# Will this change to a Trainium2 kernel pass its check?

The kernel runs 3 model parts in a row (ast, sdxl, stablelm) on the 8 cores of one Trainium2 chip. It is written with Tile and Bass and kept as a source tree under src/, which a build step joins into one file. The check builds it, runs it in the instruction-level simulator with the race detector on, and compares the outputs with a reference. The source before the change passes.

## The change

~~~diff
--- a/src/ast/config.py
+++ b/src/ast/config.py
@@ -1,9 +1,10 @@
-from src.common.shapes import CORES, PART
+from src.common.quad import AXES, FOUR
+from src.common.shapes import PART
 LAYERS = 2
 WIDTH = 768
 COLS = WIDTH // PART
 WHOLE = 1
-HIDDEN = 3072 // CORES // PART
+HIDDEN = 3072 // FOUR // PART
 WARM, WARM_UP, WARM_OUT, WARM_NORM, WARM_SUM = (12, 0), 13, 6, 8, 8
 GATHER_WAVES = 3
 EPS = "eps5"
@@ -16,8 +17,8 @@
     "ast_b_k": (None, PAIR),
     "ast_w_v": (None, None, PAIR),
     "ast_b_v": (None, PAIR),
-    "ast_w_up": (None, None, ALL),
-    "ast_b_up": (None, ALL),
-    "ast_w_down": (None, ALL, None),
+    "ast_w_up": (None, None, AXES),
+    "ast_b_up": (None, AXES),
+    "ast_w_down": (None, AXES, None),
 }
 
--- a/src/ast/mlp.py
+++ b/src/ast/mlp.py
@@ -3,19 +3,19 @@
 from src.common import mlp
 from src.common.banks import Banks
 from src.common.follow import Follow
-from src.common.gathered import Gathered
+from src.common.quad import Quad
 from src.common.products import Job
 from src.common.section import Section
 from src.common.shapes import PART
 from src.common.shares import Shares
 def follow(env, i, cols):
-    columns = Gathered(env, f"a{i}.2", cfg.COLS, cfg.GATHER_WAVES)
+    columns = Quad(env, f"a{i}.2", cfg.COLS, cfg.GATHER_WAVES)
     at = i * cfg.COLS
     return Follow(env, env.tile("a.x")[:], env.tile(f"a{i}.n2")[:], "work1", cfg.EPS, columns.mine, columns.size, lambda k: cols.col("g_m", at + k), lambda k: cols.col("b_m", at + k))
 def gather(env, i):
-    Gathered(env, f"a{i}.2", cfg.COLS, cfg.GATHER_WAVES).send()
+    Quad(env, f"a{i}.2", cfg.COLS, cfg.GATHER_WAVES).send()
 def forward(env, i, cols):
-    source, shares = Gathered(env, f"a{i}.2", cfg.COLS, cfg.GATHER_WAVES), Shares(env, f"a{i}", WAVES)
+    source, shares = Quad(env, f"a{i}.2", cfg.COLS, cfg.GATHER_WAVES), Shares(env, f"a{i}", WAVES)
     weight = env.tile(f"a{i}.wup")
     with Section(env, f"a{i}_mlp") as s:
         banks = Banks(env)
@@ -23,8 +23,7 @@
         hidden = mlp.Hidden(s, banks, env.tile(f"a{i}.hid"))
         jobs = []
         for m in range(cfg.HIDDEN):
-            bank = mlp.PAIRS[m]
-            jobs.append(Job(weight, slice(m * PART, (m + 1) * PART), bank, hidden.gelu(m, bank, cols.col("b_up", i * cfg.HIDDEN + m))))
+            jobs.append(Job(weight, slice(m * PART, (m + 1) * PART), m, hidden.gelu(m, m, cols.col("b_up", i * cfg.HIDDEN + m))))
         mlp.up(s, banks, source, cfg.COLS, jobs)
         mlp.down(s, banks, hidden, env.tile(f"a{i}.wdown"), cfg.HIDDEN, shares, cfg.HIDDEN)
 def send(env, i):
--- a/src/ast/plan.py
+++ b/src/ast/plan.py
@@ -1,5 +1,5 @@
 from src.ast import config as cfg
-from src.common import columns, gathered, shares
+from src.common import columns, gathered, quad, shares
 from src.common.arena import Buffer
 from src.common.heads import HALF
 from src.common.shapes import BF16, CORES, F32, HEAD, PART, SHARD
@@ -23,8 +23,8 @@
         Buffer(f"{a}.mf", [HEAD, CORES, 2, HALF], BF16, f"{a}.qkv", f"{a}.out"),
         Buffer(f"{a}.ms", [HEAD, CORES, HALF], BF16, f"{a}.qkv", f"{a}.out"),
         Buffer(f"{a}.n2", [SHARD, cfg.WIDTH], BF16, f"{a}.out", f"{a}.mnorm"),
-        *gathered.buffers(f"{a}.2", cfg.COLS, cfg.GATHER_WAVES, SHARD, f"{a}.out", f"{a}.up", f"{a}.qkv"),
-        Buffer(f"{a}.hid", [PART, cfg.HIDDEN, CORES * SHARD], BF16, f"{a}.up", f"{a}.up"),
+        *quad.buffers(f"{a}.2", cfg.COLS, cfg.GATHER_WAVES, f"{a}.out", f"{a}.up", f"{a}.qkv"),
+        Buffer(f"{a}.hid", [PART, cfg.HIDDEN, quad.TOKENS], BF16, f"{a}.up", f"{a}.up"),
         *shares.buffers(a, WAVES, f"{a}.mnorm", f"{a}.sum"),
     ]
 def buffers():
--- a/src/common/exchange.py
+++ b/src/common/exchange.py
@@ -2,6 +2,7 @@
 from concourse.libnrt import CoreAddress, get_dma_mask_from_physical, logical_to_physical_core_id
 from src.common.shapes import CORES
 EVERYONE = [list(range(CORES))]
+PEERS = {1: 0x000F, 2: 0x03F0, 3: 0xFC00}
 class Exchange:
     def __init__(self, env):
         self.env, self.last, self.sent = env, None, 0
@@ -19,6 +20,20 @@
         self.send([[pair] for pair in pairs], "repeat", "R p f -> S p R f")
     def swap(self, waves, settle=False):
         self.send(waves, "rearrange", "R p S f -> S p R f", settle)
+    def among_four(self, waves):
+        tc, targets = self.env.tc, [dst[:, 1:, :] for dst, _ in waves]
+        self.sent += 1
+        with tc.collective(replica_groups=EVERYONE, shared_outs=targets, sems=len(waves), stream=("four", self.sent)) as group:
+            for arm in tc.SwitchCoreId([mybir.EngineType.Pool]):
+                here = arm.logical - arm.logical % CORES
+                for arrived, (dst, source) in zip(group.sems, waves):
+                    for k, engines in PEERS.items():
+                        there = logical_to_physical_core_id(here + (arm.logical % CORES ^ k), arm.node_id_4)
+                        assert engines & get_dma_mask_from_physical(arm.pa.phys, there) == engines
+                        core = CoreAddress.from_physical(there)
+                        group.remote_dma(dst[:, k, :], source(k), remote_sem=arrived, pid=core.pnc, routing_id=core.rid, dma_engine_mask=engines)
+            for arrived, target in zip(group.sems, targets):
+                self.last = group.wait_inc(arrived, sum(engines.bit_count() for engines in PEERS.values()), acquire=[target])
     def on_first(self, work):
         for arm in self.env.tc.SwitchCoreId([mybir.EngineType.SP]):
             if arm.logical % CORES == 0:
--- a/src/common/mlp.py
+++ b/src/common/mlp.py
@@ -1,43 +1,42 @@
 from src.common import products
-from src.common.products import Job, pair, wide
+from src.common.products import Job
+from src.common.quad import FOUR, TOKENS
 from src.common.shapes import ACT, ALU, PART, SHARD
-PAIRS = (0, 2, 4, 6)
+BANKS = 8
 class Hidden:
     def __init__(self, s, banks, tile):
         self.s, self.env, self.banks, self.tile, self.ready = s, s.env, banks, tile, {}
     def block(self, m):
-        return wide(self.tile[:, m, :])
+        return self.tile[:, m, :]
     def gelu(self, m, bank, bias):
         def done(made):
-            token = self.s.do("act", self.env.nc.scalar.activation, self.block(m), pair(self.banks, bank, slice(0, PART)), ACT.Gelu_apprx_tanh, bias=bias, needs=(made,))
+            token = self.s.do("act", self.env.nc.scalar.activation, self.block(m), self.banks.flat(bank)[:, :TOKENS], ACT.Gelu_apprx_tanh, bias=bias, needs=(made,))
             self.ready[m] = (token,)
-            self.banks.release(bank, 2, token)
+            self.banks.release(bank, 1, token)
         return done
     def gate(self, m, bank, bias):
         def done(made):
             here, nc = self.block(m), self.env.nc
             needs = (made, *self.ready[m])
-            token = self.s.do("dve", nc.vector.scalar_tensor_tensor, out=here, in0=pair(self.banks, bank, slice(0, PART)), scalar=bias, in1=here, op0=ALU.add, op1=ALU.mult, needs=needs)
+            token = self.s.do("dve", nc.vector.scalar_tensor_tensor, out=here, in0=self.banks.flat(bank)[:, :TOKENS], scalar=bias, in1=here, op0=ALU.add, op1=ALU.mult, needs=needs)
             self.ready[m] = (token,)
-            self.banks.release(bank, 2, token)
+            self.banks.release(bank, 1, token)
         return done
 def up(s, banks, source, depth, jobs):
-    for first in range(0, len(jobs), len(PAIRS)):
+    for first in range(0, len(jobs), BANKS):
         rounds = [range(depth)] if first else source.rounds()
-        products.run(s, banks, source.group, jobs[first : first + len(PAIRS)], rounds, begun=None if first else s.env.stream.signal)
+        products.run(s, banks, source.tokens, jobs[first : first + BANKS], rounds, begun=None if first else s.env.stream.signal, pieces=1)
 def down(s, banks, hidden, weight, depth, shares, turn):
     env = s.env
     env.nc.scalar.preload_act_table_set(SOFTMAX_TABLE)
-    def moving(k, i):
-        return hidden.tile[:, k, i * products.PIECE : (i + 1) * products.PIECE]
     for c in range(sum(shares.waves)):
-        bank = PAIRS[(turn + c) % len(PAIRS)]
-        dst = shares.part(c).rearrange("p (i s) t -> p i s t", i=2)
-        def done(made, bank=bank, dst=dst, c=c):
-            src = pair(banks, bank, slice(0, PART)).rearrange("p i (s t) -> p i s t", t=SHARD)
+        bank = (turn + c) % BANKS
+        def done(made, bank=bank, c=c):
+            src = banks.flat(bank)[:, :TOKENS].rearrange("p (s t) -> p s t", t=SHARD)
             engine, copy = (("dve", env.nc.vector.tensor_copy), ("act", env.nc.scalar.copy))[c % 2]
-            token = s.do(engine, copy, dst, src, needs=(made,))
-            banks.release(bank, 2, token)
-        products.run(s, banks, moving, [Job(weight, slice(c * PART, (c + 1) * PART), bank, done)], [range(depth)], lambda k: hidden.ready[k])
+            banks.release(bank, 1, s.do(engine, copy, shares.part(c), src, needs=(made,)))
+        job = Job(weight, slice(c * PART, (c + 1) * PART), bank, done)
+        products.run(s, banks, lambda k, _: hidden.block(k), [job], [range(depth)], lambda k: hidden.ready[k], pieces=1)
 SOFTMAX_TABLE = "natural_log_exp_and_others"
+assert TOKENS == FOUR * SHARD
 
--- a/src/common/products.py
+++ b/src/common/products.py
@@ -6,16 +6,16 @@
     def __init__(self, weight, cols, bank, done):
         self.weight, self.cols, self.bank, self.done = weight, cols, bank, done
         self.rows = cols.stop - cols.start
-def run(s, banks, moving, jobs, rounds, ready=lambda k: (), beside=iter(()), begun=None):
+def run(s, banks, moving, jobs, rounds, ready=lambda k: (), beside=iter(()), begun=None, pieces=2):
     for part in rounds:
         last = part is rounds[-1]
         for job in jobs:
-            for i in (0, 1):
+            for i in range(pieces):
                 out = banks.flat(job.bank + i)[: job.rows, :PIECE]
                 for k in part:
                     begin, end = part is rounds[0] and k == part[0], last and k == part[-1]
                     needs = (*ready(k), *(banks.needs(job.bank + i) if begin else ()))
-                    made = s.matmul(out, job.weight[:, k, job.cols], moving(k, i), begin, end, needs, end and i == 1)
+                    made = s.matmul(out, job.weight[:, k, job.cols], moving(k, i), begin, end, needs, end and i == pieces - 1)
                     if begun and last:
                         begun = begun()
                 for other in itertools.islice(beside, 1):
--- /dev/null
+++ b/src/common/quad.py
@@ -0,0 +1,33 @@
+from src.common.arena import Buffer
+from src.common.shapes import BF16, PART, SHARD
+FOUR = 4
+TOKENS = FOUR * SHARD
+AXES = ("core_b", "hbm")
+def buffers(tag, cols, waves, first, last, free):
+    size = cols // waves
+    return [
+        b
+        for i in range(waves)
+        for b in (
+            Buffer(f"{tag}.qs{i}", [PART, size, SHARD], BF16, first, last),
+            Buffer(f"{tag}.q{i}", [PART, FOUR, size, SHARD], BF16, free, last),
+        )
+    ]
+class Quad:
+    def __init__(self, env, tag, cols, waves):
+        self.env, self.size, self.waves = env, cols // waves, waves
+        assert self.size * waves == cols
+        self.sent = [env.tile(f"{tag}.qs{i}") for i in range(waves)]
+        self.all = [env.tile(f"{tag}.q{i}") for i in range(waves)]
+    def mine(self, k):
+        return self.sent[k // self.size][:, k % self.size, :]
+    def send(self):
+        pairs = [(dst[:].rearrange("p s k t -> p s (k t)"), src[:].rearrange("p k t -> p (k t)")) for dst, src in zip(self.all, self.sent)]
+        self.env.exchange.among_four([(dst, lambda k, src=src: src) for dst, src in pairs])
+        for dst, src in pairs:
+            self.env.nc.vector.tensor_copy(dst[:, 0, :], src)
+    def rounds(self):
+        return [range(at, at + self.size) for at in range(0, self.size * self.waves, self.size)]
+    def tokens(self, k, _):
+        return self.all[k // self.size][:, :, k % self.size, :]
+
--- a/src/common/shares.py
+++ b/src/common/shares.py
@@ -1,15 +1,16 @@
 from src.common.arena import Buffer
 from src.common.banks import Banks
+from src.common.quad import FOUR
 from src.common.section import Section
-from src.common.shapes import ALU, BF16, CORES, PART, SHARD
+from src.common.shapes import ALU, BF16, PART, SHARD
 PER_BANK = 4
 def buffers(tag, waves, first, last):
     return [
         b
         for i, n in enumerate(waves)
         for b in (
-            Buffer(f"{tag}.part{i}", [PART, CORES, n, SHARD], BF16, first, last),
-            Buffer(f"{tag}.shares{i}", [PART, CORES * n * SHARD], BF16, first, last),
+            Buffer(f"{tag}.part{i}", [PART, FOUR * n * SHARD], BF16, first, last),
+            Buffer(f"{tag}.shares{i}", [PART, FOUR * n * SHARD], BF16, first, last),
         )
     ]
 class Shares:
@@ -20,33 +21,29 @@
     def part(self, c):
         for tile, n in zip(self.parts, self.waves):
             if c < n:
-                return tile[:, :, c, :]
+                return tile[:].rearrange("p (s c t) -> p s c t", c=n, t=SHARD)[:, :, c, :]
             c -= n
-    def wave(self, c):
-        return next(i for i in range(len(self.waves)) if c < sum(self.waves[: i + 1]))
     def send(self):
-        flat, waves = "p s c t -> p s (c t)", []
-        for dst, src in zip(self.shares, self.parts):
-            waves.append([(dst[:].rearrange("p (s f) -> p s f", s=CORES), src[:].rearrange(flat))])
-        self.env.exchange.swap(waves)
+        by_slot = "p (s f) -> p s f"
+        pairs = [(dst[:].rearrange(by_slot, s=FOUR), src[:].rearrange(by_slot, s=FOUR)) for dst, src in zip(self.shares, self.parts)]
+        self.env.exchange.among_four([(dst, lambda k, src=src: src[:, k, :]) for dst, src in pairs])
     def add(self, x, bias, follow, warm):
         env = self.env
         with Section(env, f"{self.tag}_sum") as s:
             banks, at, bank = Banks(env), 0, 0
             follow.begin(s, banks)
             s.warm(banks.flat(0), warm[0])
-            for tile, n in zip(self.shares, self.waves):
+            for part, tile, n in zip(self.parts, self.shares, self.waves):
                 for first in range(0, n, PER_BANK):
                     count = min(PER_BANK, n - first)
                     width = count * PART
                     out, here = banks.flat(bank)[:, :width], x[:, at : at + width]
                     s.matmul(out, env.tile("ones")[:1, :], bias[:, at : at + width], stop=False)
                     for j in range(count):
-                        starts = [(r * n + first + j) * SHARD for r in (CORES - 1, *range(CORES - 1))]
-                        pairs = [(tile[:, start : min(start + PART, tile.shape[1])], env.tile("ident")[:]) for start in starts]
-                        for i, (lhs, rhs) in enumerate(pairs):
-                            last = i == CORES - 1 and j == count - 1
-                            made = s.matmul(out[: lhs.shape[1], j * PART : (j + 1) * PART], lhs, rhs, False, last, mark=last)
+                        for r in (*range(FOUR - 1, 0, -1), 0):
+                            start, src = (r * n + first + j) * SHARD, tile if r else part
+                            lhs, last = src[:, start : min(start + PART, src.shape[1])], r == 0 and j == count - 1
+                            made = s.matmul(out[: lhs.shape[1], j * PART : (j + 1) * PART], lhs, env.tile("ident")[:], False, last, mark=last)
                     token = s.do("dve", env.nc.vector.tensor_tensor, out=here, in0=here, in1=out[:SHARD], op=ALU.add, needs=(made,))
                     follow.added(at, width, token)
                     at, bank = at + width, bank + 1
--- a/src/schedule.py
+++ b/src/schedule.py
@@ -5,6 +5,7 @@
     + ["l.norm", "s.publish", "l.qkv", "l.attn", "l.out", "l.end"]
 )
 FIRST, LAST = STAGES[0], STAGES[-1]
+NEXT_GO = ("s.wdown",)
 def run(env, work, loads):
     assert set(work) == set(STAGES), set(work) ^ set(STAGES)
     for stage in STAGES:
@@ -13,5 +14,6 @@
             work[stage]()
             for name, make in loads:
                 if env.arena.buffers[name].first == stage:
-                    env.stream.load(name.replace(".", "_"), make(), env.stream.signals if env.stream.signals > before else 0)
+                    behind = env.stream.signals if env.stream.signals > before else 0
+                    env.stream.load(name.replace(".", "_"), make(), env.stream.signals + 1 if name in NEXT_GO else behind)
 
--- a/src/sdxl/config.py
+++ b/src/sdxl/config.py
@@ -1,4 +1,5 @@
-from src.common.shapes import CORES, HEAD, PART
+from src.common.quad import AXES, FOUR
+from src.common.shapes import HEAD, PART
 WIDTH = 1280
 NEXT_WIDTH = 2048
 COLS = WIDTH // PART
@@ -6,7 +7,7 @@
 MEM_COLS = 2048 // PART
 WHOLE = 2
 MINE = (WHOLE + 1) * HEAD
-HIDDEN = 5120 // CORES // PART
+HIDDEN = 5120 // FOUR // PART
 WARM, WARM_UP, WARM_OUT, WARM_NORM, WARM_SUM = 3, 11, 6, 8, 8
 GATHER_WAVES = 5
 EPS = "eps5"
@@ -14,10 +15,10 @@
 SHARDING = {
     **{f"sdxl_w_{n}": (None, PAIR) for n in ("q", "k", "v")},
     **{f"sdxl_w_{n}": (None, ALL) for n in ("ck", "cv")},
-    "sdxl_w_gate": (None, ALL),
-    "sdxl_b_gate": (ALL,),
-    "sdxl_w_up": (None, ALL),
-    "sdxl_b_up": (ALL,),
-    "sdxl_w_down": (ALL, None),
+    "sdxl_w_gate": (None, AXES),
+    "sdxl_b_gate": (AXES,),
+    "sdxl_w_up": (None, AXES),
+    "sdxl_b_up": (AXES,),
+    "sdxl_w_down": (AXES, None),
 }
 
--- a/src/sdxl/layer.py
+++ b/src/sdxl/layer.py
@@ -5,7 +5,8 @@
         ("s.wckv", lambda: weights.cross_memory(env)),
         ("s.wqkv", lambda: weights.qkv(env)),
         ("s.wof", lambda: weights.out(env)),
-        *((f"s.w{n}", lambda n=n: weights.plain(env, n)) for n in ("cq", "co", "gate", "up", "down")),
+        *((f"s.w{n}", lambda n=n: weights.plain(env, n)) for n in ("cq", "co", "down")),
+        *((f"s.w{n}{h}", lambda n=n, h=h: weights.half(env, n, h)) for h in (0, 1) for n in ("gate", "up")),
     ]
 def first_norm(env, cols):
     return attention.follow(env, cols, (env.tile("a.x")[:], env.tile("y0")[:]))
--- a/src/sdxl/mlp.py
+++ b/src/sdxl/mlp.py
@@ -1,7 +1,7 @@
 from src.common import mlp
 from src.common.banks import Banks
 from src.common.follow import Follow
-from src.common.gathered import Gathered
+from src.common.quad import Quad
 from src.common.products import Job
 from src.common.section import Section
 from src.common.shapes import PART
@@ -9,22 +9,21 @@
 from src.sdxl import config as cfg
 from src.sdxl.plan import WAVES
 def follow(env, cols):
-    columns = Gathered(env, "s.2", cfg.COLS, cfg.GATHER_WAVES)
+    columns = Quad(env, "s.2", cfg.COLS, cfg.GATHER_WAVES)
     return Follow(env, env.tile("s.x")[:], env.tile("s.n2")[:], "work0", cfg.EPS, columns.mine, columns.size, lambda k: cols.col("g_m", k), lambda k: cols.col("b_m", k))
 def gather(env):
-    Gathered(env, "s.2", cfg.COLS, cfg.GATHER_WAVES).send()
+    Quad(env, "s.2", cfg.COLS, cfg.GATHER_WAVES).send()
 def forward(env, cols):
-    source, shares = Gathered(env, "s.2", cfg.COLS, cfg.GATHER_WAVES), Shares(env, "s", WAVES)
-    gate, lin = env.tile("s.wgate"), env.tile("s.wup")
+    source, shares = Quad(env, "s.2", cfg.COLS, cfg.GATHER_WAVES), Shares(env, "s", WAVES)
+    per = cfg.HIDDEN // 2
     with Section(env, "s_mlp") as s:
         banks = Banks(env)
         s.warm(banks.flat(0), cfg.WARM_UP)
-        hidden = mlp.Hidden(s, banks, env.tile("s.hid"))
-        jobs = []
+        hidden, jobs = mlp.Hidden(s, banks, env.tile("s.hid")), []
         for m in range(cfg.HIDDEN):
-            at, columns = mlp.PAIRS[2 * m % 4], slice(m * PART, (m + 1) * PART)
-            jobs.append(Job(gate, columns, at, hidden.gelu(m, at, cols.col("b_gate", m))))
-            jobs.append(Job(lin, columns, at + 2, hidden.gate(m, at + 2, cols.col("b_up", m))))
+            bank, columns = 2 * m % mlp.BANKS, slice(m % per * PART, (m % per + 1) * PART)
+            jobs.append(Job(env.tile(f"s.wgate{m // per}"), columns, bank, hidden.gelu(m, bank, cols.col("b_gate", m))))
+            jobs.append(Job(env.tile(f"s.wup{m // per}"), columns, bank + 1, hidden.gate(m, bank + 1, cols.col("b_up", m))))
         mlp.up(s, banks, source, cfg.COLS, jobs)
         mlp.down(s, banks, hidden, env.tile("s.wdown"), cfg.HIDDEN, shares, 2 * cfg.HIDDEN)
 def send(env):
--- a/src/sdxl/plan.py
+++ b/src/sdxl/plan.py
@@ -1,4 +1,4 @@
-from src.common import columns, gathered, shares
+from src.common import columns, gathered, quad, shares
 from src.common.arena import Buffer
 from src.common.heads import HALF
 from src.common.shapes import BF16, CORES, F32, HEAD, PART, SHARD
@@ -41,17 +41,17 @@
         Buffer("s.wqkv", [PART, cfg.COLS, 3 * cfg.MINE], BF16, "a1.up", "s.qkv"),
         Buffer("s.wof", [PART, CORES, cfg.WIDTH], BF16, "s.qkv", "s.out"),
         Buffer("s.wos", [HEAD, CORES // 2, cfg.WIDTH], BF16, "s.qkv", "s.out"),
-        Buffer("s.wgate", [PART, cfg.COLS, cfg.HIDDEN * PART], BF16, "s.out", "s.up"),
-        Buffer("s.wup", [PART, cfg.COLS, cfg.HIDDEN * PART], BF16, "s.out", "s.up"),
-        Buffer("s.wdown", [PART, cfg.HIDDEN, cfg.WIDTH], BF16, "s.out", "s.up"),
+        *(Buffer(f"s.wgate{h}", [PART, cfg.COLS, cfg.HIDDEN // 2 * PART], BF16, stage, "s.up") for h, stage in enumerate(("s.out", "s.cross"))),
+        *(Buffer(f"s.wup{h}", [PART, cfg.COLS, cfg.HIDDEN // 2 * PART], BF16, stage, "s.up") for h, stage in enumerate(("s.out", "s.cross"))),
+        Buffer("s.wdown", [PART, cfg.HIDDEN, cfg.WIDTH], BF16, "s.mnorm", "s.up"),
         Buffer("s.n1", [SHARD, cfg.WIDTH], BF16, "a1.sum", "s.norm"),
         *gathered.buffers("s.1", cfg.COLS, cfg.GATHER_WAVES, SHARD, "a1.sum", "s.qkv", "a1.mnorm"),
         *(Buffer(f"s.mu{u}", [HEAD, CORES, HALF], BF16, "s.qkv", "s.out") for u in range(2 * cfg.WHOLE + 1)),
         Buffer("s.mf", [PART, CORES, 2, HALF], BF16, "s.attn", "s.out"),
         Buffer("s.ms", [HEAD, CORES, HALF], BF16, "s.attn", "s.out"),
         Buffer("s.n2", [SHARD, cfg.WIDTH], BF16, "s.cout", "s.mnorm"),
-        *gathered.buffers("s.2", cfg.COLS, cfg.GATHER_WAVES, SHARD, "s.cout", "s.up", "s.cross"),
-        Buffer("s.hid", [PART, cfg.HIDDEN, CORES * SHARD], BF16, "s.up", "s.up"),
+        *quad.buffers("s.2", cfg.COLS, cfg.GATHER_WAVES, "s.cout", "s.up", "s.cross"),
+        Buffer("s.hid", [PART, cfg.HIDDEN, quad.TOKENS], BF16, "s.up", "s.up"),
         *shares.buffers("s", WAVES, "s.mnorm", "s.sum"),
         Buffer("y1", [SHARD, cfg.NEXT_WIDTH], BF16, "s.sum", "s.publish"),
         Buffer("y1.all", [SHARD, CORES - 1, cfg.WIDTH], BF16, "s.sum", "l.attn"),
--- a/src/sdxl/weights.py
+++ b/src/sdxl/weights.py
@@ -25,6 +25,9 @@
     return [(by_pair[0], view[:size]), (by_pair[1], view[size + HEAD :]), (env.tile("s.wos")[:], view[size : size + HEAD])]
 def plain(env, name):
     return [(env.tile(f"s.w{name}")[:], env.ins[f"sdxl_w_{name}"].rearrange(BY_BLOCK, p=PART))]
+def half(env, name, h):
+    width = cfg.HIDDEN // 2 * PART
+    return [(env.tile(f"s.w{name}{h}")[:], env.ins[f"sdxl_w_{name}"].rearrange(BY_BLOCK, p=PART)[:, :, h * width : (h + 1) * width])]
 class Vectors(Columns):
     def __init__(self, env):
         super().__init__(env, "s", COLUMNS)
~~~

## Review

The diff adds among_four to src/common/exchange.py, with masks in PEERS, one stream per call and a wait on 16 increments per wave. In the whole file, how do the existing send and swap name their streams, scope their semaphores and wait, and does anything there differ from among_four?

~~~text
$ cat -n src/common/exchange.py | sed -n '1,60p'
1	from concourse import mybir
2	from concourse.libnrt import CoreAddress, get_dma_mask_from_physical, logical_to_physical_core_id
3	from src.common.shapes import CORES
4	EVERYONE = [list(range(CORES))]
5	class Exchange:
6	    def __init__(self, env):
7	        self.env, self.last, self.sent = env, None, 0
8	    def send(self, waves, kind, pattern, settle=False):
9	        tc = self.env.tc
10	        targets = [dst for wave in waves for dst, _ in wave]
11	        with tc.collective(replica_groups=EVERYONE, shared_outs=targets, sems=len(waves)) as group:
12	            for i, (arrived, wave) in enumerate(zip(group.sems, waves)):
13	                count = 0
14	                for dst, src in wave:
15	                    count += group.remote_dma_broadcast_einops(dst, src, remote_sem=arrived, **{kind: pattern})
16	                held = settle and i == len(waves) - 1
17	                self.last = group.wait_inc(arrived, count, acquire=[dst for dst, _ in wave], block_collective=held)
18	    def gather(self, pairs):
19	        self.send([[pair] for pair in pairs], "repeat", "R p f -> S p R f")
20	    def swap(self, waves, settle=False):
21	        self.send(waves, "rearrange", "R p S f -> S p R f", settle)
22	    def on_first(self, work):
23	        for arm in self.env.tc.SwitchCoreId([mybir.EngineType.SP]):
24	            if arm.logical % CORES == 0:
25	                work(self.env.nc.sync)
26	    def to_first(self, pairs):
27	        tc, targets = self.env.tc, [dst for dst, _ in pairs]
28	        self.sent += 1
29	        with (
30	            tc.issue_after(self.last.ins),
31	            tc.collective(replica_groups=EVERYONE, shared_outs=targets, sems=len(pairs), stream=("first", self.sent)) as group,
32	        ):
33	            for arm in tc.SwitchCoreId([mybir.EngineType.Pool]):
34	                rank = arm.logical % CORES
35	                chip = [logical_to_physical_core_id(arm.logical - rank + r, arm.node_id_4) for r in range(CORES)]
36	                masks = [get_dma_mask_from_physical(core, chip[0]) for core in chip]
37	                first = CoreAddress.from_physical(chip[0])
38	                if not rank:
39	                    group.wait_entry_barrier(synchronizes=[])
40	                for arrived, (dst, src) in zip(group.sems, pairs):
41	                    if rank:
42	                        group.remote_dma(dst[:, rank - 1, :], src, remote_sem=arrived, pid=first.pnc, routing_id=first.rid, dma_engine_mask=masks[rank])
43	                    else:
44	                        group.wait_inc(arrived, sum(mask.bit_count() for mask in masks[1:]), acquire=[dst])
~~~

The existing send opens its collective without a stream and lets the library count its increments; to_first is the one in these lines that names a stream, and it adds issue_after and a wait on the entry barrier. Where does the library define collective, remote_dma, wait_inc, wait_entry_barrier and the meaning of stream?

~~~text
$ grep -rnE 'def (collective|remote_dma|wait_inc|wait_entry_barrier|remote_dma_broadcast_einops|get_dma_mask_from_physical|issue_after|SwitchCoreId|logical_to_physical_core_id)|shared_outs|block_collective|stream_key|[^_]stream:' lib/concourse
(library or docs, not printed)
~~~

The result placed collective, stream and their docstring in lib/concourse/kernels/custom_comms/integration.py near lines 952, 2708 and 7088 to 7284. In docs, what is said about streams and about entry barriers between successive collectives?

~~~text
$ grep -rnE 'stream=|entry barrier|shared_outs|different stream|same stream|own stream|get_dma_mask|dma_engine_mask' docs
(library or docs, not printed)
~~~

The docs lines said little about streams. The earlier result placed a function collective at lib/concourse/kernels/custom_comms/integration.py line 7088: what does its entry barrier guarantee for two collectives on different streams?

~~~text
$ cat -n lib/concourse/kernels/custom_comms/integration.py | sed -n '7088,7167p'
(library or docs, not printed)
~~~

Those lines describe another function, and the barrier question stays open. The method with sems= as called in exchange.py belongs to TileContext: where in lib/concourse/tile.py are its stream argument and entry barrier defined?

~~~text
$ grep -rnE 'stream( is|s |=stream|: Hashable)|lazy_entry|def (wait_entry_barrier|_entry_barrier|remote_dma)\b|^class .*Collective|per stream|entry_barrier' lib/concourse/tile.py
(library or docs, not printed)
~~~

The result pointed to lib/concourse/tile.py: a stream parameter at line 2331, a docstring line on streams at 2357 and a message about an entry barrier ahead of a switch at line 2572. By the docstring, may a new stream per collective run beside the default stream, and what bounds the semaphores?

~~~text
$ cat -n lib/concourse/tile.py | sed -n '2325,2404p'
(library or docs, not printed)
~~~

The docstring assigns barrier semaphores by replica groups and stream: a further stream over these groups takes a set of its own (two with alternate_barrier_sems), allocated at first use and not freed afterwards, at the price of an id and a Pool register for each semaphore; slots come from the context's ring; and alternate_barrier_sems is for bodies whose transfers do not tie all cores of a group to each other. Open hazards: stream or slot reuse, axis order behind XOR peers, NEXT_GO's signal, arena overlap. Where are exchange calls, signals and axes set?

~~~text
$ grep -rnE 'core_b|hbm|^SHARD|^CORES|PART, SHARD =|exchange\.|Exchange\(|signal|sems=|stream\.load|Streams?\(|\.rank|semaphore|TileContext' src
src/main.py:39:        env.exchange, env.stream = Exchange(env), Stream(env)
src/sdxl/config.py:13:PAIR, ALL = ("core_a", "core_b"), ("core_a", "core_b", "hbm")
src/sdxl/config.py:14:SHARDING = {
src/sdxl/memory.py:17:    env.exchange.gather([(keys, mine[:, :EACH]), (values, mine[:, EACH:])])
src/sdxl/attention.py:26:        products.run(s, banks, source.group, [job(0, 4), job(1, 6), job(2, 2)], source.rounds(), begun=env.stream.signal)
src/sdxl/attention.py:52:    env.exchange.swap([places, [(middle[:], outs[4][:])]])
src/sdxl/weights.py:36:        env.stream.load("s_vectors", self.loads + rows, env.stream.signals)
src/schedule.py:11:        before = env.stream.signals
src/schedule.py:16:                    env.stream.load(name.replace(".", "_"), make(), env.stream.signals if env.stream.signals > before else 0)
src/common/section.py:7:        self.sets = [{e: env.tc.alloc_semaphore(f"section{i}_{e}") for e in ENGINES} for i in range(sets)]
src/common/section.py:14:        self.env, self.name, self.sems = env, name, env.semaphores.take()
src/common/publish.py:3:    env.exchange.to_first([(others, mine)])
src/common/publish.py:4:    env.exchange.on_first(
src/common/shares.py:31:        self.env.exchange.swap(waves)
src/common/stream.py:4:        self.env, self.turn, self.signals = env, 0, 0
src/common/stream.py:5:        self.ring = [env.tc.alloc_semaphore(f"stream{i}") for i in range(RING)]
src/common/stream.py:6:        self.go = env.tc.alloc_semaphore("stream_go")
src/common/stream.py:7:    def signal(self):
src/common/stream.py:9:        self.signals += 1
src/common/mlp.py:27:        products.run(s, banks, source.group, jobs[first : first + len(PAIRS)], rounds, begun=None if first else s.env.stream.signal)
src/common/rows.py:19:                env.stream.signal()
src/common/gathered.py:24:        self.env.exchange.gather([(dst[:].rearrange(flat[0]), src[:].rearrange(flat[1])) for dst, src in zip(self.every, self.sent)])
src/common/env.py:9:        self.semaphores = Semaphores(self)
src/common/exchange.py:11:        with tc.collective(replica_groups=EVERYONE, shared_outs=targets, sems=len(waves)) as group:
src/common/exchange.py:31:            tc.collective(replica_groups=EVERYONE, shared_outs=targets, sems=len(pairs), stream=("first", self.sent)) as group,
src/common/shapes.py:2:CORES = 8
src/common/shapes.py:5:SHARD = TOKENS // CORES
src/ast/config.py:10:PAIR, ALL = ("core_a", "core_b"), ("core_a", "core_b", "hbm")
src/ast/config.py:11:SHARDING = {
src/ast/attention.py:36:        products.run(s, banks, source.group, jobs, source.rounds(), begun=env.stream.signal)
src/ast/attention.py:55:    env.exchange.swap([[(whole[:, :, h, :], outs[h][:]) for h in (0, 1)], [(middle[:], outs[2][:])]])
src/ast/weights.py:42:        env.stream.load("a_vectors", self.rest.loads + rows, 0)
src/stablelm/config.py:12:ALL = ("core_a", "core_b", "hbm")
src/stablelm/config.py:13:SHARDING = {
src/stablelm/attention.py:19:    env.exchange.swap([[(env.tile("l.back")[:], y[:].rearrange("p (s c) -> p s c", s=CORES))]], settle=True)
src/stablelm/attention.py:31:    env.exchange.gather([(env.tile(f"l.mall{j}")[:], env.tile(f"l.m{j}")[:]) for j in range(BLOCKS)])
src/stablelm/attention.py:50:    env.exchange.to_first([(others, mine) for others, mine, _ in pieces])
src/stablelm/attention.py:55:    env.exchange.on_first(store)
src/stablelm/weights.py:18:        env.stream.load("l_vectors", self.loads + rotary.sources(env), env.stream.signals)
~~~

The grep showed axes ordered core_a, core_b, hbm, exchange calls in default-stream gather and swap plus to_first, and signals from mlp, rows and attention. The race question left by exchange.py is slot reuse across streams: how does lib/concourse/tile.py after line 2404 choose ring slots and order a slot's next user behind its last wait?

~~~text
$ cat -n lib/concourse/tile.py | sed -n '2405,2484p'
(library or docs, not printed)
~~~

Lines 2422 to 2428 of tile.py show that a ready signal waits for the arrivals announced so far on the slots claimed for it and on those of the collective before it with its key, less what that one settled; so a later default-stream signal that reuses an among_four slot waits for its arrivals too. The first lib grep pointed to lib/concourse/open_sends.py:656: what does it demand before a sent source is overwritten?

~~~text
$ cat -n lib/concourse/open_sends.py | sed -n '606,685p'
(library or docs, not printed)
~~~

Lines 649 to 660 of open_sends.py concern descriptor ring resets under sends that count on a local semaphore, and so do not show what guards a source against an overwrite. The earlier grep placed remote_dma at lib/concourse/tile.py line 1108: how does it count engine increments, and what frees its source?

~~~text
$ cat -n lib/concourse/tile.py | sed -n '1108,1187p'
(library or docs, not printed)
~~~

Lines 1108 to 1139 of tile.py show that Tile gives the send a completion semaphore that releases its source unless local_sem names one (among_four names none), and 1157 a count of one per masked engine for the fused form. NEXT_GO makes s.wdown's load wait for a later signal. In src/common/stream.py: who raises go, and who waits for it, on which queue?

~~~text
$ cat -n src/common/stream.py | sed -n '1,60p'
1	RING = 8
2	class Stream:
3	    def __init__(self, env):
4	        self.env, self.turn, self.signals = env, 0, 0
5	        self.ring = [env.tc.alloc_semaphore(f"stream{i}") for i in range(RING)]
6	        self.go = env.tc.alloc_semaphore("stream_go")
7	    def signal(self):
8	        self.env.nc.tensor.sem_inc(self.go, 1)
9	        self.signals += 1
10	    def load(self, name, loads, behind):
11	        queue, arrived = self.env.nc.sync, self.ring[self.turn % RING]
12	        self.turn += 1
13	        tiles = {view.tensor.name: self.env.arena.by_tensor[view.tensor.name] for view, _ in loads}
14	        with self.env.tc.tile_critical(name="load_" + name, done={(arrived, 16 * len(loads)): [t[:] for t in tiles.values()]}):
15	            if behind:
16	                queue.wait_ge(self.go, behind)
17	            for view, source in loads:
18	                queue.dma_start(out=view, in_=source).then_inc(arrived, 16)
~~~

Lines 7 to 18 of stream.py show go raised by the tensor engine, and the load as a tile_critical on nc.sync that waits for go and frees its tiles through arrived. The next go for s.wdown is raised inside s.up's Section. Grep pointed to src/common/section.py: does a Section wait for its tiles as one critical?

~~~text
$ cat -n src/common/section.py | sed -n '1,60p'
1	ENGINES = ("pe", "act", "dve", "pool")
2	class Token:
3	    def __init__(self, engine, value):
4	        self.engine, self.value = engine, value
5	class Semaphores:
6	    def __init__(self, env, sets=2):
7	        self.sets = [{e: env.tc.alloc_semaphore(f"section{i}_{e}") for e in ENGINES} for i in range(sets)]
8	        self.turn = 0
9	    def take(self):
10	        self.turn += 1
11	        return self.sets[self.turn % len(self.sets)]
12	class Section:
13	    def __init__(self, env, name):
14	        self.env, self.name, self.sems = env, name, env.semaphores.take()
15	        nc = env.nc
16	        self.queues = {"pe": nc.tensor, "act": nc.scalar, "dve": nc.vector, "pool": nc.gpsimd}
17	        self.count, self.seen, self.tiles = dict.fromkeys(ENGINES, 0), {}, {}
18	        self.last = {e: {} for e in ENGINES}
19	        self.open = {e: set() for e in ENGINES}
20	    def __enter__(self):
21	        self.done = {}
22	        self.body = self.env.tc.tile_critical(name=self.name, done=self.done)
23	        self.body.__enter__()
24	        return self
25	    def __exit__(self, *error):
26	        assert error[0] or not any(self.open.values()), f"{self.name}: the last matmul does not count"
27	        for engine in ENGINES:
28	            for name, value in self.last[engine].items():
29	                self.done.setdefault((self.sems[engine], value), []).append(self.tiles[name][:])
30	            if self.count[engine]:
31	                self.done.setdefault((self.sems[engine], self.count[engine]), [])
32	        return self.body.__exit__(*error)
33	    def need(self, engine, *tokens):
34	        for token in tokens:
35	            if token is not None and self.seen.get((engine, token.engine), 0) < token.value:
36	                self.queues[engine].wait_ge(self.sems[token.engine], token.value)
37	                self.seen[engine, token.engine] = token.value
38	    def touch(self, engine, aps):
39	        for ap in aps:
40	            name = getattr(getattr(ap, "tensor", None), "name", None)
41	            if name in self.env.arena.by_tensor:
42	                self.tiles[name] = self.env.arena.by_tensor[name]
43	                self.open[engine].add(name)
44	    def mark(self, engine, instruction):
45	        instruction.then_inc(self.sems[engine], 1)
46	        self.count[engine] += 1
47	        for name in self.open[engine]:
48	            self.last[engine][name] = self.count[engine]
49	        self.open[engine].clear()
50	        return Token(engine, self.count[engine])
51	    def do(self, engine, call, *args, needs=(), **kwargs):
52	        if engine == "pool" and self.count[engine]:
53	            needs = (*needs, Token(engine, self.count[engine]))
54	        self.need(engine, *needs)
55	        self.touch(engine, (*args, *kwargs.values()))
56	        return self.mark(engine, call(*args, **kwargs))
57	    def matmul(self, out, lhs, rhs, start=True, stop=True, needs=(), mark=False):
58	        self.need("pe", *needs)
59	        self.touch("pe", (out, lhs, rhs))
60	        instruction = self.env.nc.tensor.matmul(out, lhsT=lhs, rhs=rhs, start=start, stop=stop)
~~~

Section.py lines 20 to 31 show one tile_critical per Section with done counts per tile; whether its engines wait at entry or at first use was not shown, so the NEXT_GO order stays partly open. Arena placement was not opened either. Which outcome does the check give for the changed kernel?

## Verdict

1. The change exchanges MLP columns and partial sums among four cores, shards hidden weights four ways, uses single PSUM banks, splits s.wgate and s.wup, and loads s.wdown behind the next go.
2. Barriers: send ties all cores on the default stream (exchange.py 8-21). among_four ties four, but each call has a fresh stream; by tile.py 2338-2341 a further stream over these groups takes barrier semaphores of its own.
3. Slots: tile.py 2422-2425 makes the ready signal wait for the arrivals announced so far on reused slots, less those settled by the collective before. Each wave has its own slot and waits for 4+6+6=16, so every peer is needed. Closed, if remote_dma counts one per engine as 1156-1157 say of the fused form.
4. Sources: tile.py 1121-1123 gives each send without local_sem, as here, a completion semaphore that releases its source. Closed.
5. Values: XOR slots match on sender and receiver; core_a leads the axes (sdxl/config.py 13), so each aligned four likely holds all shards. The sum skips received slot 0 and reads the local part.
6. Heaviest risk: s.wdown's load blocks nc.sync until go (stream.py 16), raised inside s.up, which also reads s.wdown. The tensor engine raises go before down. If Tile waits at first use, as the warm-up and rounds suggest, it proceeds; if at Section entry, it deadlocks. Open, likely harmless.
7. Open: arena capacity and overlap, DMA masks, and Pool registers; all likely fit.

Forecast: passes.

## The check

~~~text
tile_stack_ast_sdxl_stablelm.py: 47 modules, 1860 lines
Relative error of output 0 in the simulator: 3.856e-03
Relative error of output 1 in the simulator: 4.675e-03
Relative error of output 2 in the simulator: 4.691e-03
1 passed
~~~

## What the pass rests on

The check passed with 1860 lines built and relative errors below 5e-03, so the open points on NEXT_GO and memory did not fire; the pass does not say why. The fresh stream per among_four call stands out, since its bodies tie four cores of eight. What else does lib/concourse/tile.py say of barrier turns and untied cores?

~~~text
$ grep -rnE 'alternate_barrier_sems|tie every|ties every|own signal|counts for the barrier|_last_checked|same barrier|barrier before' lib/concourse/tile.py
(library or docs, not printed)
~~~

The docstring in lib/concourse/tile.py offers alternate_barrier_sems, for bodies that do not tie all cores of a group to each other, to keep a signal from counting for an earlier barrier. What does lib/concourse/race_detector.pyi name as a semaphore race?

~~~text
$ grep -rnE 'SemaphoreRace|class |increment|ambiguous|concurrent' lib/concourse/race_detector.pyi
(library or docs, not printed)
~~~

The grep of tile.py pointed to lines 610 and 619, in the class text of TileCollectiveContext, on collectives that have barrier semaphores in common; race_detector.pyi lists SemaphoreRace at line 42 without its rule. What does the class text promise when two adjacent collectives share one stream and tie four cores each?

~~~text
$ cat -n lib/concourse/tile.py | sed -n '603,660p'
(library or docs, not printed)
~~~

Lines 612 to 623 of tile.py bear on the question: where successive collectives have groups, stream and the alternate_barrier_sems setting in common, they put a core's ready signal k+1 behind its own receives of collective k, and say nothing of the other four cores. Adjacent among_four calls around one MLP would then share barrier semaphores. Does the kernel fail when the stream name stops changing?

The numbered stream gives each among_four call its own barrier semaphores. Its body ties four cores of eight. With one name, the gather and the share exchange around an MLP share barrier semaphores. A core may finish its quad's gather, run the MLP and raise its second ready signal while a core of the other quad still waits for the first barrier. That signal can stand for a missing first one, so the race detector should report a SemaphoreRace on a barrier semaphore.

~~~diff
--- a/src/common/exchange.py
+++ b/src/common/exchange.py
@@ -23,7 +23,7 @@
     def among_four(self, waves):
         tc, targets = self.env.tc, [dst[:, 1:, :] for dst, _ in waves]
         self.sent += 1
-        with tc.collective(replica_groups=EVERYONE, shared_outs=targets, sems=len(waves), stream=("four", self.sent)) as group:
+        with tc.collective(replica_groups=EVERYONE, shared_outs=targets, sems=len(waves), stream="four") as group:
             for arm in tc.SwitchCoreId([mybir.EngineType.Pool]):
                 here = arm.logical - arm.logical % CORES
                 for arrived, (dst, source) in zip(group.sems, waves):
~~~

The build should succeed and the simulator run should stop with a SemaphoreRace on a Pool barrier semaphore of stream four, likely at the second among_four call, where a later ready signal is not ordered with the first barrier's wait.

~~~text
tile_stack_ast_sdxl_stablelm.py: 47 modules, 1860 lines
E   concourse.bass_interp.WorkerRaceCondition: Worker process crashed during simulation: 5 (exit code 1), 6 (exit code 1), 7 (exit code 1), 8 (exit code 1)
E   Worker 5 raised bass_rust.SemaphoreRace: core 1 (I-5479) increments semaphore 254:monotonic_254 from 16 to 18 and is ordered neither after Pool (I-729)'s wait for it >= 16 nor after core 4 (I-708) (incremented it to 2), core 6 (I-708) (incremented it to 4), core 0 (I-708) (incremented it to 6), core 7 (I-708) (incremented it to 8), core 5 (I-708) (incremented it to 10), core 2 (I-708) (incremented it to 12), core 1 (I-708) (incremented it to 14), core 3 (I-708) (incremented it to 16), which that wait counted: on hardware it may land first and be what that wait saw instead.
E   (The other workers' errors are in this exception's `raised`, and on stderr.)
1 failed
~~~

## Why

In src/common/exchange.py each among_four call opens a collective over all eight cores, but its sends stay within an aligned four. By the class text in lib/concourse/tile.py, collectives over these groups without entry= or alternate_barrier_sems have their barrier semaphores in common within one stream and apart between streams. With the stream ("four", self.sent), new at each call, the check passed. With "four" as the sole change, worker 5 (core 4) raised a SemaphoreRace: core 1, of the other four, raised monotonic_254 from 16 to 18, ordered neither after Pool's wait for 16 nor after the increments that wait counted. The runs do not isolate the s.wdown load, arena placement or DMA masks. In these runs among_four passed with a fresh stream name per call and failed under one shared name; send held on the default stream.

Read before the verdict: src/common/exchange.py:1-60, lib/concourse/kernels/custom_comms/integration.py:7088-7167, lib/concourse/tile.py:2325-2404, lib/concourse/tile.py:2405-2484, lib/concourse/open_sends.py:606-685, lib/concourse/tile.py:1108-1187, src/common/stream.py:1-60, src/common/section.py:1-60.
